# Will this change to a Trainium2 kernel pass its check?

The kernel runs 3 model parts in a row (tinyllama, hgrn, minicpm2) on the 8 cores of one Trainium2 chip. It is written with Tile and Bass and kept as a source tree under src/, which a build step joins into one file. The check builds it, runs it in the instruction-level simulator with the race detector on, and compares the outputs with a reference. The source before the change passes.

## The change

~~~diff
--- a/src/schedule.py
+++ b/src/schedule.py
@@ -33,36 +33,46 @@
 def prompt(cx, t, h, m):
     three = range(3)
     projects, attends, outputs, x1s, ins, outs, t.ends = ([f(cx, t, i) for i in three] for f in (t_project.project, t_attend.attend, t_output.output, t_output.finish, t_in.ffn_in, t_out.ffn_out, t_out.finish))
+    entries = [t_entry.entry(cx, t, i) for i in three]
+    cx.stream.advance()
+    t_weights.rotary(cx, t.p)
     t.vectors.clear()
-    cx.stream.advance()
     cx.consts.identity(t.gains.load, cx.consts.load_masks)
     cx.exchange.open()
     t.own.load()
     t_weights.own_columns(cx, t.p)
     t.gains.turn()
-    t_entry.entry(cx, t, 0)
+    run(entries[0])
     x, here = cx.stream.get("x0")
     warm(cx, 8, x[:, 0:512], here)
     cx.stream.free("x0", *t.x_read[0], cx.pe.now())
     cx.consts.shape_mask()
     t_weights.shape_rotary(cx, t.p)
-    step(projects[0])
-    t_entry.entry(cx, t, 1)
+    step(projects[0], projects[0])
+    keep_warm(cx, 7)
     run(projects[0])
-    step(attends[0], projects[1], attends[0])
-    t_entry.entry(cx, t, 2)
+    keep_warm(cx, 2)
+    step(attends[0])
+    step(entries[1])
+    step(attends[0])
+    keep_warm(cx, 2)
+    step(projects[1])
+    step(attends[0])
+    run(entries[1])
     cx.stream.free("x1", *t.x_read[1])
+    run(attends[0])
+    step(projects[1])
+    step(entries[2])
+    run(outputs[0], projects[1], entries[2])
     cx.stream.free("x2", *t.x_read[2])
-    run(projects[1], attends[0])
-    step(attends[1])
-    run(outputs[0])
-    step(projects[2], attends[1])
-    run(projects[2], attends[1])
+    step(projects[2], attends[1], projects[2], attends[1], attends[1])
+    run(projects[2])
     step(attends[2])
-    run(outputs[1])
+    run(attends[1], outputs[1])
     t.own.turn()
     step(attends[2], attends[2])
-    run(x1s[0], attends[2], outputs[2])
+    run(attends[2])
+    run(x1s[0], outputs[2])
     t_in.join_columns(cx, t)
     weave(ins[0], x1s[1], pause(5), x1s[2])
     t.vectors.load(t.vectors.cleared)
@@ -77,6 +87,9 @@
     run(outs[1])
     weave(outs[2], pause(1), t.ends[0])
     run(t.ends[1])
+def keep_warm(cx, count):
+    w, here = cx.stream.get("w_q")
+    warm(cx, count, w[:, 0:2, :].rearrange("p k n -> p (k n)"), here)
 def recurrence(cx, t, h):
     three = range(3)
     h.glu_done, h.trail_free = t.glu_done, [t.down[2]]
--- a/src/states.py
+++ b/src/states.py
@@ -30,8 +30,7 @@
     return t, h, m
 def order_of_loads(cx, t, h, ti, hi, mi):
     gate = lambda marks, i: Gate(lambda: marks.get(i))
-    x_qkv, wo_up, down = (lambda v: (v[:4], v[4:-3], v[-3:]))(t_weights.loads(cx, ti))
+    first, down = (lambda v: (v[:-3], v[-3:]))(t_weights.loads(cx, ti))
     hgrn, minicpm2 = h_weights.loads(hi), m_weights.loads(mi)
-    rotary = lambda: t_weights.rotary(cx, t.p)
-    return [*x_qkv, rotary, *wo_up, gate(t.x1all, 1), *down, *hgrn[:-1], gate(h.x1all, 0), hgrn[-1], *minicpm2]
+    return [*first, gate(t.x1all, 1), *down, *hgrn[:-1], gate(h.x1all, 0), hgrn[-1], *minicpm2]
 
--- a/src/tinyllama/attend.py
+++ b/src/tinyllama/attend.py
@@ -4,7 +4,11 @@
 PAIRS = ((0, 1), (2, 3))
 def attend(cx, s, i):
     nc, p, n = cx.nc, s.p, T * (i + 1)
-    ready = _softmax(cx, s, i, n)
+    weighed = _weigh(cx, s, i, n)
+    yield
+    ready = {}
+    for heads, rs, sm, end in weighed:
+        ready.update(zip(heads, normalize(cx, [p.p[:, h, 0:n] for h in heads], rs, sm, end)))
     yield
     turned = [_turned(cx, s, i, n, pair, [ready[h] for h in pair]) for pair in PAIRS]
     yield
@@ -19,11 +23,11 @@
     cx.arena.wide.give(out, end)
     s.attended[i] = m
     s.mixT[i] = end
-def _softmax(cx, s, i, n):
+def _weigh(cx, s, i, n):
     nc, p = cx.nc, s.p
     groups = ((0, 2), (1, 3)) if 2 * n <= 512 else ((0,), (1,), (2,), (3,))
     cols = p.soft_cols[:, 12 * i : 12 * i + 12]
-    ready, at = {}, 0
+    topped, weighed, at = [], [], 0
     for heads in groups:
         bank, free = cx.arena.wide.take()
         cx.hold(nc.tensor, *free, s.qkT[i], cx.consts.mask_ready)
@@ -35,12 +39,13 @@
             inst = nc.tensor.matmul(f[:, j, :], q, k, start=False, stop=True, skip_group_check=True)
         m = cx.pe.tick(inst)
         nm, sm, rs = (cols[:, 4 * c + at : 4 * c + at + len(heads)] for c in range(3))
-        top = tops(cx, f, nm, m)
+        topped.append((bank, heads, f, nm, sm, rs, tops(cx, f, nm, m)))
+        at += len(heads)
+    for bank, heads, f, nm, sm, rs, top in topped:
         end = exps(cx, [p.p[:, h, 0:n] for h in heads], f, nm, sm, top, *(s.p_read.get(h) for h in heads))
         cx.arena.wide.give(bank, end)
-        ready.update(zip(heads, normalize(cx, [p.p[:, h, 0:n] for h in heads], rs, sm, end)))
-        at += len(heads)
-    return ready
+        weighed.append((heads, rs, sm, end))
+    return weighed
 def _turned(cx, s, i, n, pair, ready):
     nc, p = cx.nc, s.p
     bank, free = cx.arena.small.take()
--- a/src/tinyllama/entry.py
+++ b/src/tinyllama/entry.py
@@ -15,6 +15,7 @@
         end = cx.dve.tick(nc.vector.tensor_tensor(p.hT[i][:, k0 : k0 + 8, :], bank.h.rearrange("p (k t) -> p k t", t=128), gain, ALU.mult))
         cx.arena.small.give(bank, end)
         s.hT[i].append(end)
+    yield
     ss, mean, r = (p.cols[:, 3 * i + j : 3 * i + j + 1] for j in range(3))
     squared = squares(cx, p.wide_junk[:], x[:], ss, here)
     s.r[i] = inverse_root(cx, r, mean, ss, D, squared)
--- a/src/tinyllama/plan.py
+++ b/src/tinyllama/plan.py
@@ -28,7 +28,7 @@
     p.mixed = [tile("mix", f"mixed{i}", [128, 8, 256]) for i in three]
     p.x1all = [tile("entry", f"x1all{i}", [128, 8, 258]) for i in three]
     p.parts = [tile("parts", f"parts{i}", [128, 8, 256]) for i in three]
-    p.wide_junk = tile("entry", "wide_junk", [128, 2048], at=0)
+    p.wide_junk = tile("entry", "wide_junk", [128, 2048], at=2 * 4128)
     p.stage = [tile("work", f"stage{i}", [128, 8, 256]) for i in range(2)]
     p.stage.append(tile("work", "stage2", [128, 8, 256], at=8192))
     p.p = tile("work", "p", [128, 4, 384])
--- a/src/tinyllama/project.py
+++ b/src/tinyllama/project.py
@@ -14,6 +14,8 @@
         lo += width
         if i == 2:
             cx.stream.free(n, m)
+        if n == "w_q":
+            yield
     s.projected[i] = m
     heads = bank.f[:, 0 : QUERY + E].rearrange("p (h e) -> p h e", e=E)
     read, end = rotate(cx, rot[:, 0:5, :], heads, p.cos[:, i, :], p.sin[:, i, :], r, p.first[:], p.second[:], m, s.r[i], p.ready, s.turned.get(i - 2))
--- a/src/tinyllama/weights.py
+++ b/src/tinyllama/weights.py
@@ -46,7 +46,7 @@
 def rotary(cx, p):
     ins, sem = cx.inputs("tinyllama"), cx.tc.alloc_semaphore("tinyllama_rotary")
     for j, n in enumerate(("cos", "sin")):
-        cx.nc.sync.dma_start(out=p.cs[:, :, j, :], in_=ins[n].rearrange("(i p) e -> p i e", p=128)).then_inc(sem, 16)
+        cx.nc.gpsimd.dma_start(out=p.cs[:, :, j, :], in_=ins[n].rearrange("(i p) e -> p i e", p=128)).then_inc(sem, 16)
     p.cs_in = Mark(sem, 32)
 def shape_rotary(cx, p):
     dve = cx.nc.vector
~~~

## Review

The diff moves wide_junk in src/tinyllama/plan.py from byte 0 to byte 2 * 4128 of the entry region. Question: which tiles are placed in the entry region, at which offsets, and who shares bytes with the moved wide_junk?

~~~text
$ cat -n src/tinyllama/plan.py | sed -n '1,75p'
1	from types import SimpleNamespace
2	from src.common.types import F32
3	def plan(cx):
4	    tile, three = cx.arena.tile, range(3)
5	    p = SimpleNamespace()
6	    p.cs = tile("const", "cs", [128, 3, 2, 32])
7	    p.cos, p.sin = tile("const", "cosf", [128, 3, 64], F32), tile("const", "sinf", [128, 3, 64], F32)
8	    p.cols = tile("const", "cols", [128, 16], F32)
9	    p.soft_cols = tile("const", "soft_cols", [128, 36], F32)
10	    p.junk = tile("early", "junk", [128, 256], F32)
11	    p.hT = [tile("early", f"hT{i}", [128, 16, 128]) for i in three]
12	    p.qkT = tile("early", "qkT", [128, 3, 384])
13	    p.v = tile("early", "v", [128, 3, 64])
14	    p.first, p.second = (tile("early", n, [128, 5, 64], F32) for n in ("first", "second"))
15	    p.rot = [tile("early", f"rot{i}", [128, 6, 64]) for i in range(2)]
16	    cx.arena.reuse("early", 1024)
17	    p.glu = [tile("early", f"glu{i}", [128, 512], F32) for i in three]
18	    p.row = [tile("early", f"row{i}", [128, 128], F32) for i in three]
19	    cx.arena.reuse("early", 13312)
20	    p.hid = [tile("early", f"hid{i}", [128, 768]) for i in three]
21	    p.y0m = [tile("early", f"y0m{i}", [128, 258]) for i in three]
22	    p.mixT = [tile("flow", f"mixT{i}", [128, 256]) for i in three]
23	    p.x1 = tile("flow", "x1", [128, 3, 256], F32)
24	    p.x1m = [tile("flow", f"x1m{i}", [128, 258]) for i in three]
25	    p.y0 = [tile("flow", f"y0_{i}", [128, 256]) for i in three]
26	    p.xb = [tile("flow", f"xb{i}", [128, 256]) for i in range(2)]
27	    p.xown = tile("flow", "xown", [128, 3, 256])
28	    p.mixed = [tile("mix", f"mixed{i}", [128, 8, 256]) for i in three]
29	    p.x1all = [tile("entry", f"x1all{i}", [128, 8, 258]) for i in three]
30	    p.parts = [tile("parts", f"parts{i}", [128, 8, 256]) for i in three]
31	    p.wide_junk = tile("entry", "wide_junk", [128, 2048], at=0)
32	    p.stage = [tile("work", f"stage{i}", [128, 8, 256]) for i in range(2)]
33	    p.stage.append(tile("work", "stage2", [128, 8, 256], at=8192))
34	    p.p = tile("work", "p", [128, 4, 384])
35	    p.pT = tile("work", "pT", [128, 4, 384])
36	    return p
~~~

Lines 29 and 31 of src/tinyllama/plan.py put the x1all tiles (8*258 two-byte elements, 4128 bytes each) in the entry region, and wide_junk moves from x1all0 onto x1all2, if BF16 is the default type. Question: in which order does src/schedule.py call entry, project, attend, output and finish before the change?

~~~text
$ cat -n src/schedule.py | sed -n '1,80p'
1	from src.common.context import Context
2	from src.common.order import at_gap, pause, run, step, weave
3	from src.common.pipes import warm
4	from src.hgrn import ffn_in as h_in, ffn_out as h_out, gates as h_gates, output as h_output, weights as h_weights
5	from src.minicpm2 import cache as m_cache, entry as m_entry, ffn as m_ffn, output as m_output, project as m_project
6	from src.minicpm2 import scores as m_scores, values as m_values, warm as m_warm, weights as m_weights
7	from src.states import states
8	from src.tinyllama import attend as t_attend, entry as t_entry, ffn_in as t_in, ffn_out as t_out, output as t_output
9	from src.tinyllama import project as t_project, weights as t_weights
10	def build(tc, ins, outs):
11	    cx = Context(tc, ins, outs)
12	    with cx.stack:
13	        t, h, m = states(cx)
14	        with cx.critical("prompt"):
15	            prompt(cx, t, h, m)
16	        with cx.critical("recurrence"):
17	            recurrence(cx, t, h)
18	            recurrence_feed_forward(cx, h)
19	            arrived(cx, t.p.mixed, t.rows)
20	        store(cx, outs[0], t.p.mixed)
21	        tc.no_sync_barrier()
22	        with cx.critical("decode_attention"):
23	            decode_attention(cx, h, m)
24	        with cx.critical("decode_hidden"):
25	            decode_hidden(cx, h, m)
26	        store(cx, outs[1], h.p.parts)
27	        tc.no_sync_barrier()
28	        with cx.critical("decode_last"):
29	            m_ffn.ffn_out(cx, m)
30	            cx.exchange.finish()
31	            arrived(cx, [m.p.y2all], [m.y2all])
32	        cx.nc.sync.dma_start(out=outs[2][:, :], in_=flat(m.p.y2all))
33	def prompt(cx, t, h, m):
34	    three = range(3)
35	    projects, attends, outputs, x1s, ins, outs, t.ends = ([f(cx, t, i) for i in three] for f in (t_project.project, t_attend.attend, t_output.output, t_output.finish, t_in.ffn_in, t_out.ffn_out, t_out.finish))
36	    t.vectors.clear()
37	    cx.stream.advance()
38	    cx.consts.identity(t.gains.load, cx.consts.load_masks)
39	    cx.exchange.open()
40	    t.own.load()
41	    t_weights.own_columns(cx, t.p)
42	    t.gains.turn()
43	    t_entry.entry(cx, t, 0)
44	    x, here = cx.stream.get("x0")
45	    warm(cx, 8, x[:, 0:512], here)
46	    cx.stream.free("x0", *t.x_read[0], cx.pe.now())
47	    cx.consts.shape_mask()
48	    t_weights.shape_rotary(cx, t.p)
49	    step(projects[0])
50	    t_entry.entry(cx, t, 1)
51	    run(projects[0])
52	    step(attends[0], projects[1], attends[0])
53	    t_entry.entry(cx, t, 2)
54	    cx.stream.free("x1", *t.x_read[1])
55	    cx.stream.free("x2", *t.x_read[2])
56	    run(projects[1], attends[0])
57	    step(attends[1])
58	    run(outputs[0])
59	    step(projects[2], attends[1])
60	    run(projects[2], attends[1])
61	    step(attends[2])
62	    run(outputs[1])
63	    t.own.turn()
64	    step(attends[2], attends[2])
65	    run(x1s[0], attends[2], outputs[2])
66	    t_in.join_columns(cx, t)
67	    weave(ins[0], x1s[1], pause(5), x1s[2])
68	    t.vectors.load(t.vectors.cleared)
69	    h_weights.bias(cx, h.p)
70	    m_weights.rotary(cx, m.p)
71	    run(ins[1])
72	    t.vectors.turn()
73	    h_weights.forget_bias(cx, h)
74	    m_weights.shape_rotary(cx, m.p)
75	    run(ins[2])
76	    run(outs[0])
77	    run(outs[1])
78	    weave(outs[2], pause(1), t.ends[0])
79	    run(t.ends[1])
80	def recurrence(cx, t, h):
~~~

The offsets are known; the writers are not. Question: what does entry write into wide_junk?

~~~text
$ cat -n src/tinyllama/entry.py | sed -n '1,40p'
1	from src.common.norm import inverse_root, squares
2	from src.common.pipes import turn
3	from src.common.types import ALU
4	from src.tinyllama.config import D, STEP
5	def entry(cx, s, i):
6	    nc, p = cx.nc, s.p
7	    x, here = cx.stream.get(f"x{i}")
8	    s.hT[i] = []
9	    for half in range(2):
10	        k0 = 8 * half
11	        cols = [512 * (k // STEP) + k % STEP for k in range(k0, k0 + 8)]
12	        bank, m = turn(cx, [(lambda h, k=k: h[:, 128 * k : 128 * k + 128], x[:, c : c + 512 - STEP + 1 : STEP]) for k, c in enumerate(cols)], here)
13	        gain = s.gains.cols[:, k0 : k0 + 8].unsqueeze(2).to_broadcast([128, 8, 128])
14	        cx.hold(nc.vector, m, s.gains.ready)
15	        end = cx.dve.tick(nc.vector.tensor_tensor(p.hT[i][:, k0 : k0 + 8, :], bank.h.rearrange("p (k t) -> p k t", t=128), gain, ALU.mult))
16	        cx.arena.small.give(bank, end)
17	        s.hT[i].append(end)
18	    ss, mean, r = (p.cols[:, 3 * i + j : 3 * i + j + 1] for j in range(3))
19	    squared = squares(cx, p.wide_junk[:], x[:], ss, here)
20	    s.r[i] = inverse_root(cx, r, mean, ss, D, squared)
21	    s.x_read[i] = m, squared
~~~

Lines 19 to 21 of src/tinyllama/entry.py show that squares is given wide_junk, that the inverse root gives s.r[i] and that s.x_read[i] is set to m and squared; the new yield stands before all three. Question, from the diff hunk on src/tinyllama/project.py: which stage of project reads s.r[i], and which banks does it hold across yields?

~~~text
$ cat -n src/tinyllama/project.py | sed -n '1,50p'
1	from src.common.pipes import chain, turn
2	from src.common.rope import rotate
3	from src.common.types import ACT
4	from src.tinyllama.config import E, KEYS, QKV, QUERY, SCORE_SCALE, T
5	def project(cx, s, i):
6	    nc, p = cx.nc, s.p
7	    hT, r, rot = p.hT[i], p.cols[:, 3 * i + 2 : 3 * i + 3], p.rot[i % 2]
8	    bank, free = cx.arena.wide.take()
9	    lo, waits = 0, {0: [*free, s.hT[i][0]], 8: [s.hT[i][1]]}
10	    for n, width in (("w_q", QUERY), ("w_k", KEYS), ("w_v", KEYS)):
11	        w, here = cx.stream.get(n)
12	        waits[0].append(here)
13	        m = cx.pe.tick(chain(cx, bank.f[:, lo : lo + width], [(hT[:, k, :], w[:, k, :]) for k in range(16)], waits))
14	        lo += width
15	        if i == 2:
16	            cx.stream.free(n, m)
17	    s.projected[i] = m
18	    heads = bank.f[:, 0 : QUERY + E].rearrange("p (h e) -> p h e", e=E)
19	    read, end = rotate(cx, rot[:, 0:5, :], heads, p.cos[:, i, :], p.sin[:, i, :], r, p.first[:], p.second[:], m, s.r[i], p.ready, s.turned.get(i - 2))
20	    cx.hold(nc.vector, end)
21	    end = cx.dve.tick(nc.vector.tensor_copy(rot[:, 5, :], rot[:, 4, :]))
22	    cx.hold(nc.scalar, read)
23	    s.v[i] = cx.act.tick(nc.scalar.activation(p.v[:, i, :], bank.f[:, QUERY + E : QKV], ACT.Copy, scale=r))
24	    cx.arena.wide.give(bank, s.v[i])
25	    yield
26	    flat = rot[:].rearrange("p h e -> p (h e)")
27	    bank, m = turn(cx, [(lambda h, b=b: h[:, T * b : T * b + T], flat[:, 128 * b : 128 * b + 128]) for b in range(3)], end)
28	    s.turned[i] = m
29	    t = slice(T * i, T * i + T)
30	    blocks = bank.h[:, 0:384].rearrange("p (b t) -> p b t", t=T)
31	    cx.hold(nc.scalar, m)
32	    cx.act.tick(nc.scalar.activation(p.qkT[:, 0:2, t], blocks[:, 0:2, :], ACT.Copy, scale=SCORE_SCALE))
33	    s.qkT[i] = cx.act.tick(nc.scalar.activation(p.qkT[:, 2, t], blocks[:, 2, :], ACT.Copy))
34	    cx.arena.small.give(bank, s.qkT[i])
~~~

The schedule lines 49 to 65 of src/schedule.py interleave attends with projects and outputs. Question, from the diff hunk on src/tinyllama/attend.py: how many wide and small banks does attend hold at each stage, and what guards p.p and p.pT against the block before?

~~~text
$ cat -n src/tinyllama/attend.py | sed -n '1,70p'
1	from src.common.softmax import exps, normalize, tops
2	from src.common.types import ACT
3	from src.tinyllama.config import HEADS, T
4	PAIRS = ((0, 1), (2, 3))
5	def attend(cx, s, i):
6	    nc, p, n = cx.nc, s.p, T * (i + 1)
7	    ready = _softmax(cx, s, i, n)
8	    yield
9	    turned = [_turned(cx, s, i, n, pair, [ready[h] for h in pair]) for pair in PAIRS]
10	    yield
11	    out, free = cx.arena.wide.take()
12	    cx.hold(nc.tensor, *free, *s.v.values())
13	    for pair, mark in zip(PAIRS, turned):
14	        m = _mix(cx, s, i, pair, out, mark)
15	        if pair is PAIRS[0]:
16	            yield
17	    cx.hold(nc.vector, m)
18	    end = cx.dve.tick(nc.vector.tensor_copy(p.mixT[i][:], out.f[:, 0:256]))
19	    cx.arena.wide.give(out, end)
20	    s.attended[i] = m
21	    s.mixT[i] = end
22	def _softmax(cx, s, i, n):
23	    nc, p = cx.nc, s.p
24	    groups = ((0, 2), (1, 3)) if 2 * n <= 512 else ((0,), (1,), (2,), (3,))
25	    cols = p.soft_cols[:, 12 * i : 12 * i + 12]
26	    ready, at = {}, 0
27	    for heads in groups:
28	        bank, free = cx.arena.wide.take()
29	        cx.hold(nc.tensor, *free, s.qkT[i], cx.consts.mask_ready)
30	        f = bank.f[:, 0 : n * len(heads)].rearrange("p (h n) -> p h n", n=n)
31	        nc.tensor.matmul(f[:, :, n - T : n], cx.consts.eye[:], cx.consts.mask[:].unsqueeze(1).to_broadcast([128, len(heads), T]), start=True, stop=False, skip_group_check=True)
32	        for j, h in enumerate(heads):
33	            lo = 64 * (h % 2)
34	            q, k = p.qkT[lo : lo + 64, h // 2, n - T : n], p.qkT[lo : lo + 64, 2, 0:n]
35	            inst = nc.tensor.matmul(f[:, j, :], q, k, start=False, stop=True, skip_group_check=True)
36	        m = cx.pe.tick(inst)
37	        nm, sm, rs = (cols[:, 4 * c + at : 4 * c + at + len(heads)] for c in range(3))
38	        top = tops(cx, f, nm, m)
39	        end = exps(cx, [p.p[:, h, 0:n] for h in heads], f, nm, sm, top, *(s.p_read.get(h) for h in heads))
40	        cx.arena.wide.give(bank, end)
41	        ready.update(zip(heads, normalize(cx, [p.p[:, h, 0:n] for h in heads], rs, sm, end)))
42	        at += len(heads)
43	    return ready
44	def _turned(cx, s, i, n, pair, ready):
45	    nc, p = cx.nc, s.p
46	    bank, free = cx.arena.small.take()
47	    cx.hold(nc.tensor, *free, *ready)
48	    for j, h in enumerate(pair):
49	        for b in range(i + 1):
50	            at = n * j + T * b
51	            inst = nc.tensor.transpose(bank.h[:, at : at + T], p.p[:, h, T * b : T * b + T], cx.consts.eye[:])
52	    m = cx.pe.tick(inst)
53	    s.p_read.update({h: m for h in pair})
54	    cx.hold(nc.scalar, m, *(s.pT_read.get(h) for h in pair))
55	    out = p.pT[:, pair[0] : pair[1] + 1, 0:n]
56	    end = cx.act.tick(nc.scalar.activation(out, bank.h[:, 0 : 2 * n].rearrange("p (h n) -> p h n", n=n), ACT.Copy))
57	    cx.arena.small.give(bank, end)
58	    return end
59	def _mix(cx, s, i, pair, out, turned):
60	    nc, p = cx.nc, s.p
61	    cx.hold(nc.tensor, turned)
62	    for b in range(i + 1):
63	        for h in pair:
64	            lo, c = 64 * (h % 2), T * (h // 2)
65	            inst = nc.tensor.matmul(out.f[lo : lo + 64, c : c + T], p.v[:, b, :], p.pT[:, h, T * b : T * b + T], start=b == 0, stop=b == i)
66	    m = cx.pe.tick(inst)
67	    s.pT_read.update({h: m for h in pair})
68	    return m
~~~

The diff runs outputs[0] before entries[2] finishes, and x1all2 of src/tinyllama/plan.py line 29 shares bytes with the moved wide_junk. Question: what do output and finish in src/tinyllama/output.py send, into which tiles, and behind which marks?

~~~text
$ cat -n src/tinyllama/output.py | sed -n '1,60p'
1	from src.common.norm import squares
2	from src.common.pipes import turn_out
3	from src.common.reduce import add_parts, groups_of, send_partial
4	from src.common.types import ALU, F32
5	from src.tinyllama.config import NEXT, REST, T
6	def output(cx, s, i):
7	    p = s.p
8	    w, here = cx.stream.get("wo")
9	    lhs = [p.mixT[i][:, 128 * k : 128 * k + 128] for k in range(2)]
10	    s.mixed[i] = yield from send_partial(cx, f"mix{i}", p.stage[i % 2], p.mixed[i], groups_of(NEXT, REST), lhs, [w[:, k, :] for k in range(2)], here, s.mixT[i], *cx.exchange.ends(f"mix{i - 2}"))
11	    if i == 2:
12	        cx.stream.free("wo", cx.pe.now())
13	def finish(cx, s, i):
14	    nc, p = cx.nc, s.p
15	    bank, m = add_parts(cx, p.mixed[i], slice(0, T), s.mixed[i])
16	    cx.hold(nc.vector, m, p.xown_in, s.x1_turned.get(i - 2))
17	    xb = p.xb[i % 2]
18	    b = cx.dve.tick(nc.vector.tensor_tensor(xb[:], bank.f[:, 0:256], p.xown[:, i, :], ALU.add))
19	    s.x1[i] = cx.dve.tick(nc.vector.tensor_tensor(p.x1[:, i, :], bank.f[:, 0:256], p.xown[:, i, :], ALU.add))
20	    cx.arena.wide.give(bank, s.x1[i])
21	    yield
22	    end = turn_out(cx, xb, 256, p.x1m[i], s.own.cols[:], b, s.own.ready)
23	    s.x1_turned[i] = cx.pe.now()
24	    stat = squares(cx, p.junk[:], p.x1[:, i, :], p.x1m[i][:].bitcast(F32)[:, 128:129], s.x1[i])
25	    s.x1all[i] = cx.exchange.gather(f"x1{i}", p.x1all[i][:], p.x1m[i][:], end, stat)
~~~

Output sends mix and finish gathers into x1all. Hazards: wide_junk over x1all2, wide banks held by _weigh and project, p.p before normalize, stream slots, reordered queues, junk or bank of warm, rotary semaphore. The diff names tile, take, stream and warm. Question: where are these defined, and which tiles lie in the entry region?

~~~text
$ grep -rnE 'tile\("entry"|"entry":|entry=|reuse\("entry|def (take|give|tile|reuse|free|get|advance|warm|turn|tops|exps|normalize|step|run|identity|squares|send_partial|load_masks|clear|critical)\(|Pool\(|Banks\(|nc\.gpsimd\.dma_start|nc\.gpsimd\.(wait|sem)' src
src/minicpm2/plan.py:10:    p.xall = [tile("entry", f"xall3_{i}", [128, 8, 50], at=800 * i) for i in range(2)]
src/minicpm2/plan.py:11:    p.mixall = tile("entry", "mixall3", [64, 8, ROWS], at=1600)
src/minicpm2/plan.py:12:    p.hall = tile("entry", "hall3", [120, 8, 4 * N], at=2752)
src/minicpm2/plan.py:13:    p.y2all = tile("entry", "y2all", [N, 8, OWN], at=4288)
src/minicpm2/weights.py:27:        nc.gpsimd.dma_start(out=p.cs[:, j, :], in_=ins[n].rearrange("o e -> (o e)").partition_broadcast(N)).then_inc(sem, 16)
src/common/norm.py:2:def squares(cx, junk, x, out, *after):
src/common/reduce.py:7:def send_partial(cx, name, stage, every, groups, lhs, weights, *after):
src/common/arena.py:8:    "entry": 12416,
src/common/arena.py:24:    def take(self):
src/common/arena.py:26:    def give(self, bank, *marks):
src/common/arena.py:40:    def tile(self, area, name, shape, dtype=BF16, at=None):
src/common/arena.py:47:    def reuse(self, area, at=0):
src/common/stream.py:40:    def advance(self):
src/common/stream.py:73:    def get(self, name):
src/common/stream.py:78:    def free(self, name, *marks):
src/common/order.py:26:def run(*stages):
src/common/order.py:30:def step(*stages):
src/common/consts.py:18:    def identity(self, *then):
src/common/consts.py:29:    def load_masks(self):
src/common/vectors.py:9:    def clear(self):
src/common/vectors.py:19:    def turn(self):
src/common/pipes.py:2:def warm(cx, count, rhs, *after):
src/common/pipes.py:24:def turn(cx, blocks, *after):
src/common/context.py:22:    def critical(self, name):
src/common/softmax.py:2:def tops(cx, scores, nm, *after):
src/common/softmax.py:5:def exps(cx, ps, scores, nm, total, *after):
src/common/softmax.py:11:def normalize(cx, ps, scratch, total, *after):
src/tinyllama/plan.py:29:    p.x1all = [tile("entry", f"x1all{i}", [128, 8, 258]) for i in three]
src/tinyllama/plan.py:31:    p.wide_junk = tile("entry", "wide_junk", [128, 2048], at=0)
src/hgrn/plan.py:8:    p.y0T = [tile("entry", f"y0T{i}", [128, 8, 258], at=4128 * i) for i in three]
src/hgrn/plan.py:10:    p.x1all = [tile("entry", f"x1all2_{i}", [128, 8, 258], at=4128 * i) for i in three]
src/hgrn/weights.py:20:    cx.nc.gpsimd.dma_start(out=p.b_o[:], in_=cx.inputs("hgrn")["b_o"][:].partition_broadcast(128)).then_inc(sem, 16)
~~~

The grep shows src/common/arena.py with entry at 12416 bytes: x1all2 and wide_junk both begin at 8256 = 2*4128, and wide_junk ends at 8256 + 2048*2 = 12352. Question: how do take, give and tile in src/common/arena.py work, and how many wide and small banks exist?

~~~text
$ cat -n src/common/arena.py | sed -n '1,60p'
1	from src.common.types import BF16, F32, U8
2	AREAS = {
3	    "const": 7040,
4	    "ring": 121600,
5	    "early": 20128,
6	    "flow": 10368,
7	    "mix": 12288,
8	    "entry": 12416,
9	    "parts": 12288,
10	    "work": 16512,
11	}
12	class Placed:
13	    def __init__(self, arena, tensor):
14	        self.arena, self.tensor, self.name, self.shape = arena, tensor, tensor.name, tensor.shape
15	    def __getitem__(self, key):
16	        self.arena.touched[self.name] = self
17	        return self.tensor[key]
18	class Bank(Placed):
19	    f = property(lambda self: self[:])
20	    h = property(lambda self: self[:].bitcast(BF16))
21	class Ring:
22	    def __init__(self, banks):
23	        self.left = [(b, ()) for b in banks]
24	    def take(self):
25	        return self.left.pop(0)
26	    def give(self, bank, *marks):
27	        self.left.append((bank, marks))
28	class Arena:
29	    def __init__(self, nc, stack):
30	        self.nc, self.touched = nc, {}
31	        pad = -nc.sbuf_base % 32
32	        base = nc.sbuf_base + pad
33	        self.slab = stack.enter_context(nc.sbuf_tensor("arena", [128, pad + sum(AREAS.values())], U8))
34	        self.start, self.end, self.used = {}, {}, {}
35	        for name, size in AREAS.items():
36	            self.start[name], self.end[name], self.used[name] = base, base + size, base
37	            base += size
38	        self.banks = [Bank(self, stack.enter_context(nc.psum_tensor(f"bank{i}", [128, 512], F32))) for i in range(8)]
39	        self.small, self.wide = Ring(self.banks[0:2]), Ring(self.banks[2:8])
40	    def tile(self, area, name, shape, dtype=BF16, at=None):
41	        size = (4 if dtype == F32 else 2) * _product(shape[1:])
42	        offset = self.used[area] if at is None else self.start[area] + at
43	        assert offset + size <= self.end[area], f"{name}: {size} bytes at {offset - self.start[area]} of area {area}"
44	        if at is None:
45	            self.used[area] = -(-(offset + size) // 32) * 32
46	        return Placed(self, self.nc.alloc_sbuf_tensor_at(name, list(shape), dtype, offset=offset))
47	    def reuse(self, area, at=0):
48	        self.used[area] = self.start[area] + at
49	def _product(xs):
50	    n = 1
51	    for x in xs:
52	        n *= x
53	    return n
~~~

The pools are 2 small and 6 wide banks (src/common/arena.py line 39): four banks in _weigh for block 2 fit. The diff reorders stream.advance, get and free and drops rotary from the load list. Question: does src/common/stream.py depend on the order of frees, or on list positions?

~~~text
$ cat -n src/common/stream.py | sed -n '1,80p'
1	from src.common.order import Mark
2	class Load:
3	    def __init__(self, name, shape, pieces, calm=False):
4	        self.name, self.shape, self.pieces, self.calm = name, shape, pieces, calm
5	        self.after, self.freed, self.mark, self.tile = [], None, None, None
6	    def bytes(self):
7	        n = 2
8	        for x in self.shape[1:]:
9	            n *= x
10	        return -(-n // 32) * 32
11	class Pad:
12	    def __init__(self, size):
13	        self.size = size
14	class Gate:
15	    def __init__(self, mark):
16	        self.mark = mark
17	class Stream:
18	    SEMS = 14
19	    def __init__(self, cx, loads):
20	        self.cx, self.queue = cx, [x for x in loads if not isinstance(x, Pad)]
21	        self.loads = {x.name: x for x in loads if isinstance(x, Load)}
22	        self.sems = [cx.tc.alloc_semaphore(f"stream{k}") for k in range(self.SEMS)]
23	        self.calm_sems = [cx.tc.alloc_semaphore(f"calm{k}") for k in range(2)]
24	        self.counts, self.sent = {}, 0
25	        size = cx.arena.end["ring"] - cx.arena.start["ring"]
26	        head, live = 0, []
27	        for x in loads:
28	            if isinstance(x, Pad):
29	                head += x.size
30	            if not isinstance(x, Load):
31	                continue
32	            if head + x.bytes() > size:
33	                head = 0
34	            lo, hi = head, head + x.bytes()
35	            x.after = [y for a, b, y in live if a < hi and lo < b]
36	            left = [(a, min(b, lo), y) for a, b, y in live if a < lo] + [(max(a, hi), b, y) for a, b, y in live if b > hi]
37	            live = left + [(lo, hi, x)]
38	            x.tile = cx.arena.tile("ring", x.name, x.shape, at=lo)
39	            head = hi
40	    def advance(self):
41	        cx, nc = self.cx, self.cx.nc
42	        while self.queue and self._may_go(self.queue[0]):
43	            x = self.queue.pop(0)
44	            if isinstance(x, Gate):
45	                cx.hold(nc.sync, x.mark())
46	                continue
47	            if callable(x):
48	                x()
49	                continue
50	            if not x.pieces:
51	                x.mark = [m for y in x.after for m in y.freed]
52	                continue
53	            for y in x.after:
54	                cx.hold(nc.sync, *y.freed)
55	            if x.calm:
56	                for n, piece in enumerate(x.pieces):
57	                    x.mark = [x.mark[-1] if n else None, self._send(x, [piece], self.calm_sems[n % 2])]
58	            else:
59	                self.sent += 1
60	                x.mark = self._send(x, x.pieces, self.sems[self.sent % self.SEMS])
61	    def _send(self, x, pieces, sem):
62	        sp, count = self.cx.nc.sync, self.counts.get(sem.name, 0)
63	        if count:
64	            self.cx.hold(sp, Mark(sem, count))
65	        for part, source in pieces:
66	            source = source(sp) if callable(source) else source
67	            sp.dma_start(out=part(x.tile), in_=source).then_inc(sem, 16)
68	            count += 16
69	        self.counts[sem.name] = count
70	        return Mark(sem, count)
71	    def _may_go(self, x):
72	        return x.mark() is not None if isinstance(x, Gate) else callable(x) or all(y.freed is not None for y in x.after)
73	    def get(self, name):
74	        self.advance()
75	        x = self.loads[name]
76	        assert x.mark is not None, f"{name} has not been sent for"
77	        return x.tile, x.mark
78	    def free(self, name, *marks):
79	        self.loads[name].freed = marks
80	        self.advance()
~~~

Stream places loads in list order; a Load goes out on nc.sync after the frees of its old bytes, and get asserts that it was sent (src/common/stream.py lines 36 to 77). Question: in src/tinyllama/weights.py does wo need bytes of x0, x1 or x2, now that outputs[0] precedes the x2 free?

~~~text
$ cat -n src/tinyllama/weights.py | sed -n '1,65p'
1	from concourse import bass
2	from src.common.order import Mark
3	from src.common.rows import cut, plain
4	from src.common.stream import Load, Pad
5	from src.common.types import ALU
6	from src.tinyllama.config import D, FF, HALF, KEYS, NEXT, NEXT_D, OWN, QUERY, REST, STEP, T, TILES, WHOLE
7	def loads(cx, ins):
8	    x = [Load(f"x{i}", [128, D], [(lambda t: t[:], ins["x"][T * i : T * i + T, :])]) for i in range(TILES)]
9	    view = lambda n: ins[n].rearrange("(g p j) n -> p g (j n)", p=128, j=STEP)
10	    qkv = [Load(n, [128, 16, w], [(lambda t: t[:].rearrange("p (g j) n -> p g (j n)", j=STEP), view(n))]) for n, w in (("w_q", QUERY), ("w_k", KEYS), ("w_v", KEYS))]
11	    gu = [Load(n, [128, 16, FF], _rows_of_x1(ins[n])) for n in ("w_gate", "w_up")]
12	    down = ins["w_down"][0 : 128 * WHOLE, :].rearrange("(k p) n -> p k n", p=128)
13	    wd = [Load(f"wd{j}", [128, 2, D], cut([(lambda t: t[:], down[:, 2 * j : 2 * j + 2, :])], 1), calm=True) for j in range(2)]
14	    wd.append(Load("wd2", [128, 2, D], [(lambda t: t[:, 0, :], down[:, 4, :]), (lambda t: t[0:HALF, 1, :], ins["w_down"][128 * WHOLE : FF, :])], calm=True))
15	    return [
16	        x[0],
17	        *qkv,
18	        *x[1:],
19	        Load("wo", [128, 2, D], plain(ins["w_o"])),
20	        Pad(5632),
21	        *gu,
22	        Load("gu_half", [128, 16, 2 * HALF], []),
23	        *wd,
24	    ]
25	def _rows_of_x1(w):
26	    out = [(lambda t: t[:].rearrange("p (c h) n -> p c h n", h=2)[:, :, 0], w[0:NEXT_D, :].rearrange("(c r) n -> r c n", r=NEXT)[0:128])]
27	    for c in range(8):
28	        for h, row in enumerate((NEXT * c + 128, NEXT_D + REST * c)):
29	            out.append((lambda t, c=c, h=h: t[64 * h : 64 * h + 64, 2 * c + 1], w[row : row + REST, :]))
30	    return out
31	def gain_pieces(ins):
32	    return [(slice(0, 4), slice(0, 512), ins["g_a"].rearrange("(g n) -> g n", g=4))]
33	def own_pieces(cx, ins):
34	    g = ins["g_m"]
35	    return [
36	        (0, slice(0, 128), lambda e: g[bass.ds(cx.pid(e) * NEXT, 128)]),
37	        (1, slice(0, 64), lambda e: g[bass.ds(cx.pid(e) * NEXT + 128, 64)]),
38	        (1, slice(64, 128), lambda e: g[bass.ds(cx.pid(e) * REST + NEXT_D, 64)]),
39	    ]
40	def own_columns(cx, p):
41	    pool, sem = cx.nc.gpsimd, cx.tc.alloc_semaphore("xown_in")
42	    x, pid = cx.inputs("tinyllama")["x"].rearrange("(i p) n -> p i n", p=T), cx.pid(cx.nc.gpsimd)
43	    pool.dma_start(out=p.xown[:, :, 0:NEXT], in_=x[:, :, bass.ds(pid * NEXT, NEXT)]).then_inc(sem, 16)
44	    pool.dma_start(out=p.xown[:, :, NEXT:OWN], in_=x[:, :, bass.ds(pid * REST + NEXT_D, REST)]).then_inc(sem, 16)
45	    p.xown_in = Mark(sem, 32)
46	def rotary(cx, p):
47	    ins, sem = cx.inputs("tinyllama"), cx.tc.alloc_semaphore("tinyllama_rotary")
48	    for j, n in enumerate(("cos", "sin")):
49	        cx.nc.sync.dma_start(out=p.cs[:, :, j, :], in_=ins[n].rearrange("(i p) e -> p i e", p=128)).then_inc(sem, 16)
50	    p.cs_in = Mark(sem, 32)
51	def shape_rotary(cx, p):
52	    dve = cx.nc.vector
53	    cx.hold(dve, p.cs_in)
54	    for h in range(2):
55	        cx.dve.tick(dve.tensor_copy(p.cos[:, :, 32 * h : 32 * h + 32], p.cs[:, :, 0, :]))
56	        p.ready = cx.dve.tick(dve.tensor_scalar(p.sin[:, :, 32 * h : 32 * h + 32], p.cs[:, :, 1, :], (-1.0, 1.0)[h], None, ALU.mult))
~~~

By its list position wo follows x0, w_q, w_k, w_v, x1 and x2 and comes long before the ring wraps, so it needs no x2 free. The new keep_warm of the diff calls warm between the stages of the prompt. Question: which PSUM bank does warm in src/common/pipes.py write, and does it honour and return marks?

~~~text
$ cat -n src/common/pipes.py | sed -n '1,50p'
1	from src.common.types import ACT
2	def warm(cx, count, rhs, *after):
3	    bank, free = cx.arena.wide.take()
4	    cx.hold(cx.nc.tensor, *free, *after)
5	    for _ in range(count):
6	        inst = cx.nc.tensor.matmul(bank.f[:, 0 : rhs.shape[-1]], cx.consts.eye[:], rhs, start=True, stop=True)
7	    cx.arena.wide.give(bank, cx.pe.tick(inst))
8	def chain(cx, out, pairs, waits=None):
9	    pe, last = cx.nc.tensor, len(pairs) - 1
10	    for k, (lhsT, rhs) in enumerate(pairs):
11	        if waits and k in waits:
12	            cx.hold(pe, *waits[k])
13	        inst = pe.matmul(out, lhsT, rhs, start=k == 0, stop=k == last)
14	    return inst
15	def blocks_in_turn(cx, blocks, tiles, cut, waits, then):
16	    pe = cx.nc.tensor
17	    for last, ks in ((False, range(cut)), (True, range(cut, len(tiles)))):
18	        cx.hold(pe, *(then if last else ()))
19	        for (out, first, w), hold in zip(blocks, waits):
20	            cx.hold(pe, *(() if last else hold))
21	            for k in ks:
22	                inst = pe.matmul(out, w(k), tiles[k], start=first and k == 0, stop=k == len(tiles) - 1, skip_group_check=True)
23	            yield cx.pe.tick(inst) if last else None
24	def turn(cx, blocks, *after):
25	    pe, bank = cx.nc.tensor, cx.arena.small.take()
26	    bank, free = bank
27	    cx.hold(pe, *free, cx.consts.ready, *after)
28	    for out, in_ in blocks:
29	        k = in_.shape[0]
30	        lo = in_.base_partition()
31	        inst = pe.transpose(out(bank.h), in_, cx.consts.eye[lo : lo + k, lo : lo + k])
32	    return bank, cx.pe.tick(inst)
33	def turn_out(cx, x, width, out, gains, *after):
34	    nc, n = cx.nc, x.shape[0]
35	    widths = [min(128, width - 128 * b) for b in range(-(-width // 128))]
36	    bank, mark = turn(cx, [(lambda h, b=b, w=w: h[0:w, n * b : n * b + n], x[:, 128 * b : 128 * b + w]) for b, w in enumerate(widths)], *after)
37	    cx.hold(nc.scalar, mark)
38	    for b, w in enumerate(widths):
39	        inst = nc.scalar.activation(out[0:w, n * b : n * b + n], bank.h[0:w, n * b : n * b + n], ACT.Copy, scale=gains[0:w, b : b + 1])
40	        end = cx.act.tick(inst)
41	    cx.arena.small.give(bank, end)
42	    return end
~~~

warm takes a ring bank, holds its marks on nc.tensor and gives it back behind a PE tick, so it shares no live bank. Question: on which engine does squares write junk, and on which does tops run?

~~~text
$ grep -rnE 'junk|total|scratch|\bnm\b|\(ps|for p in ps|for stage in|next\(|def (step|run|weave|rotate|add_parts|inverse_root|gather)|hold\([a-z.]*vector|hold\([a-z.]*(gpsimd|scalar)' src/common
src/common/norm.py:2:def squares(cx, junk, x, out, *after):
src/common/norm.py:3:    cx.hold(cx.nc.scalar, cx.squared, *after)
src/common/norm.py:4:    cx.squared = cx.act.tick(cx.nc.scalar.activation(junk, x, ACT.Square, accum_out=out))
src/common/norm.py:6:def inverse_root(cx, out, mean, ss, width, *after):
src/common/norm.py:8:    cx.hold(nc.vector, *after)
src/common/norm.py:12:def gathered_root(cx, cols, every, slots, width, n, *after):
src/common/norm.py:16:    cx.hold(nc.vector, *after)
src/common/norm.py:24:    cx.hold(nc.scalar, m)
src/common/reduce.py:18:            cx.hold(nc.vector, m, *after)
src/common/reduce.py:21:            cx.hold(nc.scalar, m, *after)
src/common/reduce.py:27:def add_parts(cx, every, rows, arrived):
src/common/order.py:26:def run(*stages):
src/common/order.py:30:def step(*stages):
src/common/order.py:32:        next(s, None)
src/common/order.py:39:def weave(main, *others):
src/common/order.py:43:            if next(left[0], left) is left:
src/common/rows.py:22:    cx.hold(cx.nc.scalar, *after)
src/common/consts.py:25:        cx.hold(nc.scalar, self.half_ready)
src/common/consts.py:27:        cx.hold(nc.vector, here)
src/common/consts.py:35:        cx.hold(nc.vector, self.mask_in)
src/common/rope.py:2:def rotate(cx, out, heads, cos, sin, scale, first, second, *after):
src/common/rope.py:5:    cx.hold(nc.vector, *after)
src/common/rope.py:10:    cx.hold(nc.vector, a, read)
src/common/vectors.py:26:        cx.hold(nc.scalar, m)
src/common/pipes.py:37:    cx.hold(nc.scalar, mark)
src/common/exchange.py:11:    def gather(self, name, every, mine, *after):
src/common/exchange.py:45:        self.cx.hold(self.cx.nc.gpsimd, self.opened, *self.ends(""))
src/common/glu.py:6:    cx.hold(nc.vector, *after)
src/common/glu.py:8:    cx.hold(nc.scalar, m)
src/common/glu.py:11:    cx.hold(nc.vector, s, read)
src/common/glu.py:13:def glu_rows(cx, out, gate, up, scale, scratch, *after):
src/common/glu.py:15:    cx.hold(nc.scalar, *after)
src/common/glu.py:16:    s = cx.act.tick(nc.scalar.activation(scratch, gate, ACT.Silu, scale=scale))
src/common/glu.py:17:    cx.hold(nc.vector, s, *after)
src/common/glu.py:18:    return s, cx.dve.tick(nc.vector.scalar_tensor_tensor(out, up, scale, scratch, ALU.mult, ALU.mult))
src/common/context.py:31:        self.hold(self.nc.gpsimd, self.pool.now(), *marks)
src/common/softmax.py:2:def tops(cx, scores, nm, *after):
src/common/softmax.py:3:    cx.hold(cx.nc.vector, *after)
src/common/softmax.py:4:    return cx.dve.tick(cx.nc.vector.tensor_reduce(nm, scores, AX.X, ALU.max, negate=True))
src/common/softmax.py:5:def exps(cx, ps, scores, nm, total, *after):
(48 lines in all)
~~~

The last grep showed squares on nc.scalar behind cx.squared (src/common/norm.py lines 3 and 4) and tops on nc.vector; it did not show the bodies of exps, normalize, run or exchange, so these stay open. Question: does the changed kernel pass the check with wide_junk at bytes 8256 to 12352 and the later x1 and x2 entries?

## Verdict

1. The change delays entries 1 and 2, splits attend and project, adds keep_warm, moves wide_junk and moves rotary to nc.gpsimd.
2. The main risk is wide_junk against the x1 gathers. At 0 it shared x1all0, which peers may now fill before squares of entry 2. At 8256 to 12352 it shares x1all2 (8256 to 12384), not x1all1 (4128 to 8256). The x1all2 gather follows finish(2), which needs mixed2; this core's part depends through mixT2 and rotate on r2, so on squares. Likely ordered; reduce.py and exchange.py were not read in full.
3. Banks: arena.py line 39 gives six wide ones. _weigh for block 2 holds four with no other holder; _weigh for block 1 holds two beside one of project. warm takes and gives with marks.
4. p.p: attends[1] is turned before attends[2] weighs, so p_read (attend.py line 53) is current; pT_read is set by the mix before the next turn.
5. project waits for s.r[i] after its new yield; entries 1 and 2 finish before that step.
6. Stream: wo lies behind x2 in the ring and needs no free. w_q is freed in projects[2], after the last keep_warm.
7. rotary keeps its own semaphore, count 32, and shape_rotary waits for it; the exchange work on nc.gpsimd was not read.
8. Open parts weigh little: the kernel likely passes.

Forecast: passes.

## The check

~~~text
tile_stack_tinyllama_hgrn_minicpm2.py: 46 modules, 1594 lines
Relative error of output 0 in the simulator: 4.346e-03
Relative error of output 1 in the simulator: 6.054e-03
Relative error of output 2 in the simulator: 5.971e-03
1 passed
~~~

## What the pass rests on

The run passed, which does not say why. The candidate is the new offset of wide_junk in src/tinyllama/plan.py line 31, away from x1all0. Question: does src/common/exchange.py order a gather of x1 behind the mix exchanges of the other cores, which would protect offset 0 as well?

~~~text
$ cat -n src/common/exchange.py | sed -n '1,60p'
1	from functools import reduce
2	from operator import and_
3	from concourse.replica_groups import get_cc_xor_peer_info
4	from src.common.order import Mark
5	from src.common.types import F32, I32
6	NODE = 128
7	class Exchange:
8	    ARRIVALS = 16
9	    def __init__(self, cx):
10	        self.cx, self.sent = cx, []
11	    def gather(self, name, every, mine, *after):
12	        return self._send(name, every, mine, after, repeat="R p f -> S p R f")
13	    def scatter(self, name, every, mine, *after):
14	        return self._send(name, every, mine, after, rearrange="R p (S f) -> S p R f")
15	    def _send(self, name, every, mine, after, **pattern):
16	        cx, pool = self.cx, self.cx.nc.gpsimd
17	        arrived, done = (cx.tc.alloc_semaphore(f"{name}_{end}") for end in ("in", "out"))
18	        cx.hold(pool, *after)
19	        pool.remote_dma_broadcast_einops(every.bitcast(I32), mine.bitcast(I32), remote_sem=arrived, local_sem=done, **pattern)
20	        end = Mark(done, pool.remote_dma_broadcast_local_sem_inc)
21	        self.sent.append((name, end))
22	        return Mark(arrived, self.ARRIVALS)
23	    def to_first(self, name, tiles, *after):
24	        cx, pool = self.cx, self.cx.nc.gpsimd
25	        arrived, done = (cx.tc.alloc_semaphore(f"{name}_{end}") for end in ("in", "out"))
26	        cx.hold(pool, *after)
27	        for arm in pool.switch_core_id(n=NODE):
28	            routes = [get_cc_xor_peer_info(arm.logical - arm.logical % 8 + r, r) for r in range(8)]
29	            mask = reduce(and_, (x.peer_dma_mask for x in routes))
30	            each, mine = len(tiles) * mask.bit_count(), routes[arm.logical % 8]
31	            for every, own in tiles:
32	                lo, n = arm.logical % 8 * own.shape[1], own.shape[1]
33	                pool.remote_dma(every[:, lo : lo + n], own, remote_sem=arrived, local_sem=done, pid=mine.peer_pid, routing_id=mine.peer_routing_id, dma_engine_mask=mask)
34	            if arm.logical % 8:
35	                pool.sem_inc(arrived, 8 * each)
36	        self.sent.append((name, Mark(done, each)))
37	        return Mark(arrived, 8 * each)
38	    def open(self):
39	        cx, t = self.cx, self.cx.consts.minus_half
40	        every = cx.arena.tile("const", "hello", [128, 8, 1], F32)
41	        self.opened = self.gather("hello", every[:], t[:], cx.consts.half_ready)
42	    def ends(self, *kinds):
43	        return [end for name, end in self.sent if name.startswith(kinds)]
44	    def finish(self):
45	        self.cx.hold(self.cx.nc.gpsimd, self.opened, *self.ends(""))
~~~

The grep over src/common left the bodies of send_partial and add_parts unshown. src/tinyllama/output.py line 10 calls send_partial and line 15 calls add_parts. Question: which marks order the banks, the stage tiles and the send in src/common/reduce.py?

~~~text
$ cat -n src/common/reduce.py | sed -n '1,45p'
1	from src.common.types import ACT
2	def groups_of(own, rest=0):
3	    out = [(slice(2 * own * j, 2 * own * (j + 1)), lambda t, j=j: t[:, 2 * j : 2 * j + 2, 0:own], own) for j in range(4)]
4	    if rest:
5	        out.append((slice(8 * own, 8 * (own + rest)), lambda t: t[:, :, own : own + rest], rest))
6	    return out
7	def send_partial(cx, name, stage, every, groups, lhs, weights, *after):
8	    nc, pe, ends = cx.nc, cx.nc.tensor, []
9	    for j, (cols, part, shape) in enumerate(groups):
10	        bank, free = cx.arena.wide.take()
11	        cx.hold(pe, *free, *after)
12	        width = cols.stop - cols.start
13	        for k, (lhsT, w) in enumerate(zip(lhs, weights)):
14	            inst = pe.matmul(bank.f[:, 0:width], lhsT, w[:, cols], start=k == 0, stop=k == len(lhs) - 1)
15	        m = cx.pe.tick(inst)
16	        src = bank.f[:, 0:width].rearrange("p (c n) -> p c n", n=shape)
17	        if j % 2:
18	            cx.hold(nc.vector, m, *after)
19	            end = cx.dve.tick(nc.vector.tensor_copy(part(stage), src))
20	        else:
21	            cx.hold(nc.scalar, m, *after)
22	            end = cx.act.tick(nc.scalar.activation(part(stage), src, ACT.Copy))
23	        cx.arena.wide.give(bank, end)
24	        ends.append(end)
25	        yield
26	    return cx.exchange.scatter(name, every[:], stage[:].rearrange("p c n -> p (c n)"), *ends)
27	def add_parts(cx, every, rows, arrived):
28	    pe, n = cx.nc.tensor, every.shape[2]
29	    bank, free = cx.arena.wide.take()
30	    cx.hold(pe, *free, arrived, cx.consts.ready)
31	    for c in range(8):
32	        inst = pe.matmul(bank.f[0 : rows.stop - rows.start, 0:n], cx.consts.eye[:, rows], every[:, c, :], start=c == 0, stop=c == 7)
33	    return bank, cx.pe.tick(inst)
~~~

src/common/exchange.py shows a separate arrival semaphore per exchange, and with finish in src/tinyllama/output.py the x10 gather follows the arrivals of mix0, not those of mix1; src/common/reduce.py shows that add_parts holds PE for arrivals of its own block. Question: does the check fail when wide_junk returns to offset 0 while the new order of entries stays?

The offset 2 * 4128 puts wide_junk over x1all2, whose gather follows this core's part of mix2 and so its block 2 squares. At offset 0 it covers x1all0. A peer sends x1all0 once block 0 of mix has arrived, and the send of that part by this core stands ahead of the squares of entries[2]. Nothing then orders the remote write of the peer after the local nc.scalar write of wide_junk, so the race detector should report the two.

~~~diff
--- a/src/tinyllama/plan.py
+++ b/src/tinyllama/plan.py
@@ -28,7 +28,7 @@
     p.mixed = [tile("mix", f"mixed{i}", [128, 8, 256]) for i in three]
     p.x1all = [tile("entry", f"x1all{i}", [128, 8, 258]) for i in three]
     p.parts = [tile("parts", f"parts{i}", [128, 8, 256]) for i in three]
-    p.wide_junk = tile("entry", "wide_junk", [128, 2048], at=2 * 4128)
+    p.wide_junk = tile("entry", "wide_junk", [128, 2048], at=0)
     p.stage = [tile("work", f"stage{i}", [128, 8, 256]) for i in range(2)]
     p.stage.append(tile("work", "stage2", [128, 8, 256], at=8192))
     p.p = tile("work", "p", [128, 4, 384])
~~~

The check should fail with a data race: RaceCondition between the nc.scalar write of wide_junk in squares (src/common/norm.py line 4) and the remote write of x1all0 by the x10 gather.

~~~text
tile_stack_tinyllama_hgrn_minicpm2.py: 46 modules, 1594 lines
E   concourse.bass_interp.WorkerRaceCondition: Worker process crashed during simulation: 1 (exit code 1), 2 (exit code 1), 3 (exit code 1), 4 (exit code 1), 5 (exit code 1), 6 (exit code 1)
E   Worker 1 raised bass_rust.RaceCondition: Multi-core race on timed_kernel/x1all0_175: prior op issued by core 0, current op issued by core 4 (detected on core 0)
E   WRITE(timed_kernel/x1all0_175) without proper synchronization with prior op WRITE(timed_kernel/wide_junk_181) which is core 0 Activation instruction #24, but this WRITE is only synchronized with core 0 Activation instructions through #21.
E   Prior Instruction I-658 : ACT Activation wait:S[stream6]>=16 out=[dt.bfloat16@timed_kernel/wide_junk_181_set:[[2048, 128], [1, 2048]], dt.float32@timed_kernel/cols_135_set+6:[[16, 128], [1, 1]]] in=[dt.bfloat16@timed_kernel/x2_113_set:[[2048, 128], [1, 2048]], 0, 1, 0] func=ActivationFunctionType.Square  update:S[act]++1 layer=timed_kernel
E   Current Instruction I-926 :  PL RemoteDMABroadcastHostgenTriggerAnt wait:S[act]>=42 out=[dt.int32@timed_kernel/x1all0_175_set:[[1032, 128], [1, 1032]]] in=[dt.int32@timed_kernel/x1m0_163_set:[[129, 128], [1, 129]]] contiguous_bytes=516 remote_sem=134 remote_sem_name=x10_in local_sem_update=SyncUpdate(sync_type='semaphore', id=135, ant_name='x10_out', update_mode='sem-add-imm', update_value=16, update_reg=None) src_stride_d=0 src_stride_i=262144 src_stride_j=0 dst_stride_s=516 dst_stride_i=262144 dst_stride_j=0 dim_i=128 dim_j=1 dst_shared=False cce=0 cce_dtype=0 replica_group_size=8 port_peer_only=False  layer=timed_kernel
E   Prior WRITE AP: PhysicalAccessPattern(ap=[[2048, 128], [1, 2048]], offset=0, dtype=dt.bfloat16, dynamic_ap_info=None, memref='timed_kernel/wide_junk_181', memsetref='timed_kernel/wide_junk_181_set', shape_register=None, bass_ap=None)
E   Current WRITE AP: PhysicalAccessPattern(ap=[[1032, 128], [1, 129]], offset=516, dtype=dt.int32, dynamic_ap_info=None, memref='timed_kernel/x1all0_175', memsetref='timed_kernel/x1all0_175_set', shape_register=None, bass_ap=None)
E   Shadow view of prior WRITE:67
E   Shadow view of current WRITE:550
E   Prior Instruction Traceback:
E     File "test_sim_stack_tinyllama_hgrn_minicpm2.py", line 1161, in test_tile_stack_tinyllama_hgrn_minicpm2
E       _rtest()
E     File "test_sim_stack_tinyllama_hgrn_minicpm2.py", line 867, in test_tile_stack_tinyllama_hgrn_minicpm2
E       _ret = tile_stack_tinyllama_hgrn_minicpm2_kernel(tc, ins, outs)
E     File "src/main.py:6, in tile_stack_tinyllama_hgrn_minicpm2_kernel
E       schedule__build(tc, ins, outs)
E     File "src/schedule.py:15, in schedule__build
E       schedule__prompt(cx, t, h, m)
E     File "src/schedule.py:66, in schedule__prompt
E       common_order__run(outputs[0], projects[1], entries[2])
E     File "src/common/order.py:28, in common_order__run
E       for _ in s:
E     File "src/tinyllama/entry.py:20, in tinyllama_entry__entry
E       squared = common_norm__squares(cx, p.wide_junk[:], x[:], ss, here)
E     File "src/common/norm.py:4, in common_norm__squares
E       cx.squared = cx.act.tick(cx.nc.scalar.activation(junk, x, common_types__ACT.Square, accum_out=out))
E   Current Instruction Traceback:
E     File "test_sim_stack_tinyllama_hgrn_minicpm2.py", line 1161, in test_tile_stack_tinyllama_hgrn_minicpm2
E       _rtest()
E     File "test_sim_stack_tinyllama_hgrn_minicpm2.py", line 867, in test_tile_stack_tinyllama_hgrn_minicpm2
E       _ret = tile_stack_tinyllama_hgrn_minicpm2_kernel(tc, ins, outs)
E     File "src/main.py:6, in tile_stack_tinyllama_hgrn_minicpm2_kernel
E       schedule__build(tc, ins, outs)
E     File "src/schedule.py:15, in schedule__build
E       schedule__prompt(cx, t, h, m)
E     File "src/schedule.py:75, in schedule__prompt
E       common_order__run(x1s[0], outputs[2])
E     File "src/common/order.py:28, in common_order__run
E       for _ in s:
E     File "src/tinyllama/output.py:25, in tinyllama_output__finish
...
E       pool.remote_dma_broadcast_einops(every.bitcast(common_types__I32), mine.bitcast(common_types__I32), remote_sem=arrived, local_sem=done, **pattern)
E     File "concourse/bass.py", line 830, in remote_dma_broadcast_einops
E   (The other workers' errors are in this exception's `raised`, and on stderr.)
1 failed
~~~

## Why

In src/tinyllama/plan.py the change moves wide_junk from byte 0 of the entry area, over x1all0, to 2 * 4128, over x1all2. In src/schedule.py the squares of entries[2] now come after outputs[0], so this core's mix0 send no longer follows them. With wide_junk back at 0 and the new order kept, Worker 1 raised RaceCondition: the x10 gather from core 4 wrote x1all0 on core 0, synchronized only through Activation #21, while the wide_junk write is #24. At 2 * 4128 the check passed. The likely order there runs from squares through r2 and mixT2 to mix2, which a peer's finish(2) awaits; no run isolates it. In these versions, wide_junk over x1all0 held with its last write ahead of the mix0 send and failed with it behind, while wide_junk over x1all2 held behind it.

Read before the verdict: src/tinyllama/plan.py:1-75, src/schedule.py:1-80, src/tinyllama/entry.py:1-40, src/tinyllama/project.py:1-50, src/tinyllama/attend.py:1-70, src/tinyllama/output.py:1-60, src/common/arena.py:1-60, src/common/stream.py:1-80, src/tinyllama/weights.py:1-65, src/common/pipes.py:1-50.
